# Will this change to a Trainium2 kernel pass its check?

The kernel runs 3 model parts in a row (stable3, qwenmoe, mobilellm) on the 8 cores of one Trainium2 chip. It is written with Tile and Bass and kept as a source tree under src/, which a build step joins into one file. The check builds it, runs it in the instruction-level simulator with the race detector on, and compares the outputs with a reference. The source before the change passes.

## The change

~~~diff
--- a/src/common/arena.py
+++ b/src/common/arena.py
@@ -5,8 +5,8 @@
     "tab32": ([128, WIDTH], F32), "tab16": ([128, WIDTH], BF16), "place": ([128, 4, 96], BF16), "minus_half": ([128, 12], F32),
     "stat": ([128, 64], F32), "x_all": ([96, 2560], BF16), "vec_in": ([10, 512], BF16), "rows": ([4, 864], BF16), "gates_in": ([96, 3], BF16), "vec1f": ([128, 2, 20], F32),
     "hid1": ([128, 7, 96], BF16), "y0": ([128, 512], BF16), "gain2": ([128, 512], BF16), "gates": ([128, 3, 96], F32),
-    "hid2": ([128, 12, 96], BF16), "part_a": ([96, 1152], BF16), "part_o": ([96, 1408], BF16),
-    "got_a": ([96, 1152], BF16), "got_o": ([96, 1408], BF16), "y1a": ([96, 384], BF16), "y1b": ([64, 448], BF16), "y0r": ([32, 512], BF16),
+    "hid2": ([128, 12, 96], BF16), "part2": ([96, 2048], BF16), "part_o": ([96, 512], BF16),
+    "got2": ([96, 2048], BF16), "got_o": ([96, 512], BF16), "y1a": ([96, 384], BF16), "y1b": ([64, 448], BF16), "y0r": ([32, 512], BF16),
     "xt": ([128, 2, 48], BF16), "xg": ([128, 2, 48], BF16), "sq3": ([128, 2, 48], F32), "ga": ([128, 2], F32), "turn": ([128, 128], BF16),
     "gm": ([128, 2], F32), "qk": ([128, 384], BF16), "v_new": ([32, 384], BF16), "qt": ([128, 3, 4, 6], BF16),
     "p": ([108, 193], F32), "pb": ([108, 193], BF16), "pt": ([96, 2, 108], BF16), "dg": ([108, 108], BF16), "pn": ([6, 108], BF16),
--- a/src/common/exchange.py
+++ b/src/common/exchange.py
@@ -3,8 +3,9 @@
 from concourse.replica_groups import get_cc_xor_peer_info
 from src.common.kit import CORES, F32
 LANDINGS = {
-    "y0 parts": ("got1",), "h2": ("ht2",), "y0 rows": ("out0",), "y1 parts": ("gotf",), "qkv parts": ("gq",), "mix": ("mt_all",),
-    "h4": ("h4a", "h4b", "ss_all"), "mlp parts": ("got4",), "row parts": ("got_a", "got_o"), "y2 rows": ("out2",), "rest rows": ("out0r", "out1"),
+    "y0 parts": ("got1",), "h2": ("ht2",), "y1 parts": ("gotf",), "qkv parts": ("gq",), "y1 row parts": ("got2",), "mix": ("mt_all",),
+    "rows": ("out0", "out1"), "h4": ("h4a", "h4b", "ss_all"), "rest parts": ("got_o",), "mlp parts": ("got4",), "rest rows": ("out0r",),
+    "y2 rows": ("out2",),
 }
 class Exchange:
     def __init__(self, kit):
@@ -22,17 +23,16 @@
         return self
     def broadcast(self, dst, src, **pattern):
         return self.cc.remote_dma_broadcast_einops(dst, src, remote_sem=self.came, **pattern)
-    def expect(self, count):
-        self.cc.wait_inc(self.came, count, acquire=[t[:] for t in self.tensors])
-    def rows_to_owners(self, *pairs):
+    def expect(self, count, hold=False):
+        self.cc.wait_inc(self.came, count, acquire=[t[:] for t in self.tensors], block_collective=hold)
+    def rows_to_owners(self, dst, src):
         n = 0
-        for dst, src in pairs:
-            for half in range(2):
-                rows = slice(48 * half, 48 * half + 48)
-                n += self.broadcast(dst[rows, :], src[rows, :], rearrange="R (S t) n -> S (R t) n", sizes={"t": 6})
+        for half in range(2):
+            rows = slice(48 * half, 48 * half + 48)
+            n += self.broadcast(dst[rows, :], src[rows, :], rearrange="R (S t) n -> S (R t) n", sizes={"t": 6})
         self.expect(n)
-    def features_to_owners(self, dst, src, width):
-        self.expect(self.broadcast(dst[:], src[0:48, :], rearrange="R q (S n) -> S q R n", sizes={"n": width}))
+    def features_to_owners(self, dst, src, width, hold=False):
+        self.expect(self.broadcast(dst[:], src[0:48, 0:CORES * width], rearrange="R q (S n) -> S q R n", sizes={"n": width}), hold)
     def sequences_to_owners(self, dst, src):
         self.expect(self.broadcast(dst[:].bitcast(F32), src[:].bitcast(F32), rearrange="R (S t) n -> S (R t) n", sizes={"t": 6}))
     def slots_to_all(self, dst, src):
@@ -49,10 +49,12 @@
             peer = get_cc_xor_peer_info(arm.logical, rank, node_id_4=arm.node_id_4)
             to = {"rid": peer.peer_routing_id, "pnc": peer.peer_pid, "write_sem": self.came.sem}
             moves = [([bass.Src(src)], [bass.Dst(place(rank), **to)]) for place, src in pieces]
-            self.cc.remote_dma_fused([bass.RemoteDMATransfer(pieces=moves, dma_engine_mask=peer.peer_dma_mask)])
+            engines = [e for e in range(16) if peer.peer_dma_mask >> e & 1]
+            hands = [moves[i::len(engines)] for i in range(min(len(engines), len(moves)))]
+            self.cc.remote_dma_fused([bass.RemoteDMATransfer(pieces=hand, dma_engine_mask=1 << e) for e, hand in zip(engines, hands)])
             if rank == 0:
                 come = [get_cc_xor_peer_info(arm.logical + r, r, node_id_4=arm.node_id_4).peer_dma_mask for r in range(CORES)]
-                self.expect(sum(bin(m).count("1") for m in come))
+                self.expect(sum(min(bin(m).count("1"), len(moves)) for m in come))
 def row_pieces(out, src, blocks, width, first=0):
     def place(half, n):
         return lambda r: out[48 * half + 6 * r:48 * half + 6 * r + 6, first + width * n:first + width * n + width]
--- a/src/common/outputs.py
+++ b/src/common/outputs.py
@@ -1,22 +1,14 @@
 from src.common.lines import section
-BANKS = {"y1a": 5, "y1b": 6, "y0r": 7}
-ROWS = {"y1a": (3, 384, "got_a", 0), "y0r": (1, 512, "got_o", 0), "y1b": (2, 448, "got_o", 512)}
-def rows(kit):
-    nc, mem, pe, dve, act = kit.nc, kit.mem, kit.lines["pe"], kit.lines["dve"], kit.lines["act"]
-    with section(kit, "rows") as sec:
-        for n, (name, (blocks, width, got, first)) in enumerate(ROWS.items()):
-            ps = mem.bank[BANKS[name]]
-            for c in range(blocks):
-                at = first + width * c
-                mm = nc.tensor.matmul(ps[32 * c:32 * c + 32, 0:width], lhsT=kit.c16["fold12"][:96, :], rhs=mem[got][:, at:at + width],
-                                      start=True, stop=True, tile_position=(0, 32 * c))
-            folded = pe.inc(mm)
-            eng, line, copy = ((nc.vector, dve, nc.vector.tensor_copy), (nc.scalar, act, nc.scalar.copy))[n % 2]
-            pe.wait(eng, folded)
-            line.inc(copy(out=mem[name][:], in_=ps[:32 * blocks, 0:width]))
-        for line in (dve, act):
-            for name in (*ROWS, "got_a", "got_o", "tab16"):
-                sec.ends(line, line.total, mem[name])
-            for b in BANKS.values():
-                sec.ends(line, line.total, mem.bank[b])
+def rows(kit, name, got, first, blocks, width, bank):
+    nc, mem, pe, dve = kit.nc, kit.mem, kit.lines["pe"], kit.lines["dve"]
+    with section(kit, f"rows_{name}") as sec:
+        ps = mem.bank[bank]
+        for n in range(blocks):
+            at = first + width * n
+            mm = nc.tensor.matmul(ps[32 * n:32 * n + 32, 0:width], lhsT=kit.c16["fold12"][:96, :], rhs=mem[got][:, at:at + width],
+                                  start=True, stop=True, tile_position=(0, 32 * n))
+        pe.wait(nc.vector, pe.inc(mm))
+        done = dve.inc(nc.vector.tensor_copy(out=mem[name][:], in_=ps[:32 * blocks, 0:width]))
+        for t in (mem[name], mem[got], mem["tab16"], ps):
+            sec.ends(dve, done, t)
 
--- a/src/common/stream.py
+++ b/src/common/stream.py
@@ -11,12 +11,16 @@
     tensor: object = None
     ready: int = 0
     line: object = None
+    rank: int = 0
     after: int = -1
     dmas: list = field(default_factory=list)
 class Stream:
-    def __init__(self, kit, loads):
+    def __init__(self, kit, loads, late):
         self.kit, self.loads, self.issued, self.released = kit, loads, 0, 0
         self.by_name = {ld.name: ld for ld in loads}
+        self.order = [ld for ld in loads if ld.name not in late] + [self.by_name[n] for n in late]
+        for i, ld in enumerate(self.order):
+            ld.rank = i
         self.lines = [Line(kit.tc, f"load{i}") for i in range(SEMS)]
         for line in self.lines:
             kit.lines[line.name] = line
@@ -29,8 +33,10 @@
             if at + n > RING:
                 at = 0
             ld.tensor = self.kit.mem.put(f"w{i}", ld.shape, BF16, self.kit.mem.ring_at + at)
-            over = [k for k, (a, b) in enumerate(spans) if a < at + n and at < b]
-            ld.after = max([i - SEMS] + over)
+            over = [self.loads[k].rank for k, (a, b) in enumerate(spans) if a < at + n and at < b]
+            if i >= SEMS:
+                over.append(self.loads[i - SEMS].rank)
+            ld.after = max(over, default=-1)
             spans.append((at, at + n))
             at += n
             ld.line, ld.dmas = self.lines[i % SEMS], ld.pieces(ld.tensor)
@@ -56,16 +62,17 @@
         ld.line.wait(engine, ld.ready)
         return ld.tensor
     def free(self, inst, name):
-        assert self.loads[self.released].name == name, (name, self.loads[self.released].name)
+        assert self.order[self.released].name == name, (name, self.order[self.released].name)
         self.released += 1
         self.freed.inc(inst)
     def count_of(self, name):
-        return self.loads.index(self.by_name[name]) + 1
+        return self.by_name[name].rank + 1
     def begin(self):
         self.first = self.released, self.issued
     def ends(self, sec):
         for i in range(self.first[0], self.released):
-            sec.ends(self.freed, i + 1, self.loads[i].tensor)
-        for ld in self.loads[max(self.released, self.first[1]):self.issued]:
-            sec.ends(ld.line, ld.ready, ld.tensor)
+            sec.ends(self.freed, i + 1, self.order[i].tensor)
+        for ld in self.loads[self.first[1]:self.issued]:
+            if ld.rank >= self.released:
+                sec.ends(ld.line, ld.ready, ld.tensor)
 
--- a/src/mobilellm/config.py
+++ b/src/mobilellm/config.py
@@ -9,8 +9,9 @@
 HID = 3
 ROWS_MINE = [(0, 128), (128, 16)]
 PROJECT = (0, 1, 2, 3, 4)
-XT, SQ, SPARE = 7, 6, 5
-KEY_FLIP = (5, 6)
+XT, SQ = 7, 7
+SPARE = 4
+KEY_FLIP = (0, 1)
 def loads_project(ins):
     def pieces(t):
         out = []
--- a/src/mobilellm/mlp.py
+++ b/src/mobilellm/mlp.py
@@ -13,7 +13,7 @@
     rstd = pool.inc(nc.gpsimd.tensor_tensor(out=st[:48, 51:52], in0=st[:48, 50:51], in1=mem["minus_half"][:48, 0:1], op=ALU.pow))
     pool.wait(nc.vector, rstd)
     return dve.inc(nc.vector.tensor_scalar(out=mem["rdiag"][:], in0=kit.c32["ident"][:48, 0:48], scalar1=st[:48, 51:52], scalar2=None, op0=ALU.mult))
-def run(kit):
+def run(kit, upto):
     nc, mem, stream = kit.nc, kit.mem, kit.stream
     pe, act, dve, freed = (kit.lines[n] for n in ("pe", "act", "dve", "freed"))
     r3 = mem["r4"][:].rearrange("p (o t) -> p o t", o=1).broadcast_to([128, HID, 48])
@@ -26,6 +26,8 @@
                     h = mem["h4a"][:, k, :] if k < 8 else mem["h4b"][:]
                     mm = nc.tensor.matmul(mem.bank[b][:, 48 * m:48 * m + 48], lhsT=w[:, k, 128 * m:128 * m + 128], rhs=h,
                                           start=k == 0, stop=k == TILES - 1)
+                    if m == k == 0 and name == "gate":
+                        stream.issue(upto, hold=(pe, pe.inc(mm)))
             stream.free(mm, f"mo_{name}")
             if name == "gate":
                 dve.wait(nc.tensor, diag)
@@ -61,6 +63,6 @@
         for line in (dve, act):
             for name in ("h4a", "h4b", "ss_all", "stat", "minus_half", "rdiag", "r4", "gate4", "up4", "silu4", "hid4", "part4", "gain2", "tab16", "tab32"):
                 sec.ends(line, line.total, mem[name])
-            for b in (GATE, UP, SUM, SCALE, SPARE, *DOWN):
+            for b in (GATE, UP, SUM, SCALE, *DOWN):
                 sec.ends(line, line.total, mem.bank[b])
 
--- a/src/mobilellm/project.py
+++ b/src/mobilellm/project.py
@@ -56,6 +56,6 @@
         for line in (act, dve):
             for name in ("gotf", "xt", "xg", "sq3", "pq", "ga", "gain2", "tab16", "tab32"):
                 sec.ends(line, line.total, mem[name])
-            for b in (*PROJECT, SQ, XT, SPARE):
+            for b in (*PROJECT, XT):
                 sec.ends(line, line.total, mem.bank[b])
 
--- a/src/qwenmoe/config.py
+++ b/src/qwenmoe/config.py
@@ -24,13 +24,13 @@
     return out
 def loads_down(ins, part, cols):
     first, end = cols[0][0], cols[-1][0] + cols[-1][1]
-    cut = {"a": 640, "b": 512}[part]
+    cuts = {"a": ((0, end - first),), "b": ((0, 512), (512, end - first))}[part]
     out = []
     for e in range(EXPERTS):
         w = matrix(ins, "down", e)[:, first:end]
         main, tail = w[0:256].rearrange("(k p) n -> p k n", p=128), w[256:352]
         def pieces(t, main=main, tail=tail):
-            return [(dst[..., a:b], src[..., a:b]) for a, b in ((0, cut), (cut, end - first)) for dst, src in ((t[:, 0:2, :], main), (t[:96, 2, :], tail))]
+            return [(dst[..., a:b], src[..., a:b]) for a, b in cuts for dst, src in ((t[:, 0:2, :], main), (t[:96, 2, :], tail))]
         out.append(Load(f"qw_down_{part}{e}", [128, 3, end - first], pieces))
     return out
 
--- a/src/qwenmoe/experts.py
+++ b/src/qwenmoe/experts.py
@@ -3,7 +3,6 @@
 def matmuls(kit, e, free):
     nc, mem, stream = kit.nc, kit.mem, kit.stream
     ht = mem["ht2"][:].rearrange("p r (k u t) -> p k u r t", k=16, u=2)
-    began = None
     for name, bank in (("gate", GATE[e % 2]), ("up", UP[e % 2])):
         for line, count in free:
             line.wait(nc.tensor, count)
@@ -17,10 +16,8 @@
                         mm = nc.tensor.matmul(mem.bank[bank][:rows, 96 * m:96 * m + 96], lhsT=w[:, c % STEP, at:at + rows],
                                               rhs=ht[:, J * c + j], start=c == 0 and j == 0 and m == 0,
                                               stop=c == CHUNKS - 1 and j == J - 1, skip_group_check=True)
-                        began = began or kit.lines["pe"].inc(mm)
             stream.free(mm, load)
         free = []
-    return began
 def hidden(kit, e, silu_read, tmp_read):
     nc, mem = kit.nc, kit.mem
     act, dve, freed = kit.lines["act"], kit.lines["dve"], kit.lines["freed"]
--- a/src/qwenmoe/layer.py
+++ b/src/qwenmoe/layer.py
@@ -7,20 +7,19 @@
     with section(kit, "qwenmoe") as sec:
         for name in ("sparse", "kt"):
             sec.ends(lines["pool"], lines["pool"].inc(nc.gpsimd.memset(mem[name][:], 0.0)), mem[name])
+        kit.stream.issue(upto)
         down.seed(kit, DOWN_A, A)
         read, hid = [(0, lines["dve"].entry)] * 2, [lines["dve"].entry]
         for e in range(EXPERTS):
-            began = experts.matmuls(kit, e, [] if e < 2 else [(lines["act"], read[e][0]), (lines["dve"], read[e][1])])
-            if e == 0:
-                kit.stream.issue(upto, hold=(lines["pe"], began))
+            experts.matmuls(kit, e, [] if e < 2 else [(lines["act"], read[e][0]), (lines["dve"], read[e][1])])
             silu, done, shown = experts.hidden(kit, e, read[e][1], hid[e])
             read.append((silu, done))
             hid.append(shown)
         done = down.matmuls(kit, "a", DOWN_A, A, hid[1:])
-        counts = down.store(kit, "a", DOWN_A, A, done, mem["part_a"], 0)
-        warm(kit, 7, 6)
+        counts = down.store(kit, "a", DOWN_A, A, done, mem["part2"], 0)
+        warm(kit, 7, 2)
         for line, count in counts.items():
-            for name in ("ht2", "silu2", "tmp2", "hid2", "gates", "part_a", "place", "y0"):
+            for name in ("ht2", "silu2", "tmp2", "hid2", "gates", "part2", "place", "y0"):
                 sec.ends(line, count, mem[name])
             for b in range(7):
                 sec.ends(line, count, mem.bank[b])
@@ -39,9 +38,9 @@
     mem = kit.mem
     with section(kit, "qw_rest_end") as sec:
         done = down.matmuls(kit, "b", DOWN_B, B, experts=(2, 3))
-        counts = down.store(kit, "b", DOWN_B, B, done, mem["part_o"], 512)
+        counts = down.store(kit, "b", DOWN_B, B, done, mem["part2"], 1152)
         for line, count in counts.items():
-            for name in ("hid2", "part_o"):
+            for name in ("hid2", "part2"):
                 sec.ends(line, count, mem[name])
             for b in DOWN_B:
                 sec.ends(line, count, mem.bank[b])
--- a/src/schedule.py
+++ b/src/schedule.py
@@ -17,50 +17,54 @@
 def loads(ins):
     b = qwenmoe_config.loads_down(ins, "b", qwenmoe_config.B)
     return (stable3_config.loads(ins) + qwenmoe_config.loads_in(ins) + qwenmoe_config.loads_down(ins, "a", qwenmoe_config.A)
-            + mobilellm_config.loads_project(ins) + mobilellm_config.loads_past(ins, "k") + mobilellm_config.loads_past(ins, "v")
-            + b[:2] + mobilellm_config.loads_out(ins) + b[2:] + stable3_rest.loads(ins) + mobilellm_config.loads_mlp(ins))
+            + b[:2] + mobilellm_config.loads_project(ins) + mobilellm_config.loads_past(ins, "k") + b[2:]
+            + mobilellm_config.loads_past(ins, "v") + stable3_rest.loads(ins) + mobilellm_config.loads_out(ins) + mobilellm_config.loads_mlp(ins))
+LATE = []
 def run(tc, ins, outs):
     kit = Kit(tc, ins, outs)
     mem = kit.mem = Arena(kit.nc)
     kit.lines = {name: Line(tc, name) for name in ("xin", "tab", "vin", "small", "place", "pe", "act", "dve", "pool")}
     with mem.stack, tc.manual_schedule(engines={EngineType.Pool, EngineType.SP}), Exchange(kit) as x:
-        kit.stream = Stream(kit, loads(ins))
+        kit.stream = Stream(kit, loads(ins), LATE)
         consts.embed(kit)
         first_layer(kit, mem, x)
         second_layer(kit, mem, x)
         third_layer(kit, mem, x)
 def first_layer(kit, mem, x):
-    stable3.run(kit, "qw_up11")
-    x.at("y0 parts").rows_to_owners((mem["got1"], mem["part1"]))
+    stable3.run(kit, "qw_up31")
+    x.at("y0 parts").rows_to_owners(mem["got1"], mem["part1"])
 def second_layer(kit, mem, x):
     vectors.spread(kit)
     head.run(kit)
     x.at("h2").slots_to_all(mem["ht2"], mem["h2t"])
     qwenmoe.run(kit, "mo_k")
-    x.at("y1 parts").features_to_owners(mem["gotf"], mem["part_a"], MINE)
+    x.at("y1 parts").features_to_owners(mem["gotf"], mem["part2"], MINE)
+    qwenmoe.rest_begin(kit)
 def third_layer(kit, mem, x):
     nc, outs = kit.nc, kit.outs
-    project.run(kit, "qw_down_b1")
+    project.run(kit, "mo_v")
     x.at("qkv parts").sequences_to_owners(mem["gq"], mem["pq"])
-    x.at("y0 rows").to_rank0(row_pieces(mem["out0"], mem["y0"], 4, 512))
     keys.run(kit)
+    qwenmoe.rest_end(kit)
     attend.run(kit, "mo_gate")
+    x.at("y1 row parts").rows_to_owners(mem["got2"], mem["part2"])
     x.at("mix").slots_to_all(mem["mt_all"], mem["mt"])
-    qwenmoe.rest_begin(kit)
+    stable3_rest.run(kit)
+    out.run(kit, "mo_up")
+    x.at("h4").mine_to_all(mem["h4a"], mem["h4b"], mem["pay"], mem["ss_row"], mem["ss_all"])
+    outputs.rows(kit, "y1a", "got2", 0, 3, 384, 5)
+    outputs.rows(kit, "y1b", "got2", 1152, 2, 448, 6)
+    mlp.run(kit, "mo_down")
+    x.at("rest parts").rows_to_owners(mem["got_o"], mem["part_o"])
+    x.at("rows").to_rank0(row_pieces(mem["out0"], mem["y0"], 4, 512) + row_pieces(mem["out1"], mem["y1a"], 3, 384)
+                          + row_pieces(mem["out1"], mem["y1b"], 2, 448, 1152))
     nc.sync.dma_start(out=outs[0][:, 0:2048], in_=mem["out0"][:])
-    out.run(kit, "mo_down")
-    x.at("h4").mine_to_all(mem["h4a"], mem["h4b"], mem["pay"], mem["ss_row"], mem["ss_all"])
-    qwenmoe.rest_end(kit)
-    stable3_rest.run(kit)
-    x.at("row parts").rows_to_owners((mem["got_a"], mem["part_a"]), (mem["got_o"], mem["part_o"]))
-    mlp.run(kit)
+    nc.sync.dma_start(out=outs[1][:, :], in_=mem["out1"][:])
     x.at("mlp parts").features_to_owners(mem["got4"], mem["part4"], MINE)
-    outputs.rows(kit)
-    x.at("rest rows").to_rank0(row_pieces(mem["out1"], mem["y1a"], 3, 384) + row_pieces(mem["out1"], mem["y1b"], 2, 448, 1152)
-                               + row_pieces(mem["out0r"], mem["y0r"], 1, 512))
+    outputs.rows(kit, "y0r", "got_o", 0, 1, 512, 6)
+    x.at("rest rows").to_rank0(row_pieces(mem["out0r"], mem["y0r"], 1, 512))
     finish.run(kit)
     x.at("y2 rows").to_rank0([(lambda r: mem["out2"][:, MINE * r:MINE * r + MINE], mem["y2"][:])])
-    nc.sync.dma_start(out=outs[1][:, :], in_=mem["out1"][:])
     nc.sync.dma_start(out=outs[0][:, 2048:], in_=mem["out0r"][:])
     nc.sync.dma_start(out=outs[2][:, :], in_=mem["out2"][:])
 
--- a/src/stable3/config.py
+++ b/src/stable3/config.py
@@ -18,7 +18,7 @@
     wd = ins["stable3_w_down"]
     for d in range(3):
         src = wd[256 * d:256 * d + 256, 0:MAIN].rearrange("(k p) n -> p k n", p=128)
-        out.append(Load(f"st_down{d}", [128, PER_LOAD, MAIN], lambda t, src=src: [(t[..., a:a + 1024], src[..., a:a + 1024]) for a in (0, 1024)]))
-    out.append(Load("st_down3", [96, 1, MAIN], lambda t: [(t[:, 0, a:a + 1024], wd[768:864, a:a + 1024]) for a in (0, 1024)]))
+        out.append(Load(f"st_down{d}", [128, PER_LOAD, MAIN], lambda t, src=src: [(t[:], src)]))
+    out.append(Load("st_down3", [96, 1, MAIN], lambda t: [(t[:, 0, :], wd[768:864, 0:MAIN])]))
     return out
 
--- a/src/stable3/rest.py
+++ b/src/stable3/rest.py
@@ -17,7 +17,7 @@
             mm = nc.tensor.matmul(ps, lhsT=mem["hid1"][:HID[i], i, :], rhs=w[:HID[i], i, :], start=False, stop=i == 6)
         stream.free(mm, "st_rest")
         freed.wait(nc.vector, stream.count_of("st_rest"))
-        done = dve.inc(nc.vector.tensor_copy(out=mem["part_o"][:, 0:512], in_=ps))
+        done = dve.inc(nc.vector.tensor_copy(out=mem["part_o"][:], in_=ps))
         for name in ("x_all", "hid1", "tab16", "part_o"):
             sec.ends(dve, done, mem[name])
         sec.ends(dve, done, mem.bank[BANK])
~~~

## Review

The change reorders loads, sections, exchanges and banks. This read of src/common/arena.py asks where each tile is placed, how large the ring is, and which tiles share bytes.

~~~text
$ cat -n src/common/arena.py | sed -n '1,80p'
1	from contextlib import ExitStack
2	from src.common.consts import WIDTH
3	from src.common.kit import BF16, F32
4	FIXED = {
5	    "tab32": ([128, WIDTH], F32), "tab16": ([128, WIDTH], BF16), "place": ([128, 4, 96], BF16), "minus_half": ([128, 12], F32),
6	    "stat": ([128, 64], F32), "x_all": ([96, 2560], BF16), "vec_in": ([10, 512], BF16), "rows": ([4, 864], BF16), "gates_in": ([96, 3], BF16), "vec1f": ([128, 2, 20], F32),
7	    "hid1": ([128, 7, 96], BF16), "y0": ([128, 512], BF16), "gain2": ([128, 512], BF16), "gates": ([128, 3, 96], F32),
8	    "hid2": ([128, 12, 96], BF16), "part_a": ([96, 1152], BF16), "part_o": ([96, 1408], BF16),
9	    "got_a": ([96, 1152], BF16), "got_o": ([96, 1408], BF16), "y1a": ([96, 384], BF16), "y1b": ([64, 448], BF16), "y0r": ([32, 512], BF16),
10	    "xt": ([128, 2, 48], BF16), "xg": ([128, 2, 48], BF16), "sq3": ([128, 2, 48], F32), "ga": ([128, 2], F32), "turn": ([128, 128], BF16),
11	    "gm": ([128, 2], F32), "qk": ([128, 384], BF16), "v_new": ([32, 384], BF16), "qt": ([128, 3, 4, 6], BF16),
12	    "p": ([108, 193], F32), "pb": ([108, 193], BF16), "pt": ([96, 2, 108], BF16), "dg": ([108, 108], BF16), "pn": ([6, 108], BF16),
13	    "mt": ([128, 9, 6], BF16), "mt_all": ([128, 8, 54], BF16), "x2": ([128, 2, 48], F32), "sq4": ([128, 2, 48], F32), "pay": ([128, 2, 48], BF16),
14	    "ss_row": ([1, 48], F32), "ss_all": ([8, 48], F32), "h4a": ([128, 8, 48], BF16), "h4b": ([128, 48], BF16), "rdiag": ([48, 48], F32),
15	    "r4": ([128, 48], F32), "gate4": ([128, 144], F32), "up4": ([128, 144], F32), "silu4": ([128, 144], F32), "hid4": ([128, 3, 48], BF16),
16	    "part4": ([48, 1152], BF16), "got4": ([48, 8, 144], BF16), "y2": ([48, 144], BF16), "out2": ([48, 1152], BF16),
17	    "got1": ([96, 2048], BF16), "ht2": ([128, 8, 192], BF16), "gotf": ([48, 8, 144], BF16), "gq": ([48, 1922], BF16),
18	    "out0": ([96, 2048], BF16), "out0r": ([96, 512], BF16), "out1": ([96, 2048], BF16),
19	}
20	ZONES = {
21	    "low": {
22	        "z1": (0, [96, 2560], BF16), "ht1": (5120, [128, 20, 96], BF16), "silu1": (8960, [128, 672], F32), "part1": (11648, [96, 2048], BF16),
23	        "kt": (0, [128, 18, 194], BF16), "sparse": (7008, [128, 18 * 134], BF16), "pq": (11840, [48, 1922], BF16), 
24	    },
25	    "high": {
26	        "h2": (0, [128, 512], BF16), "h2t": (1024, [128, 16, 12], BF16), "turn_parts": (1408, [128, 2, 128], F32), "sq2": (2432, [128, 512], F32),
27	        "place32": (4480, [128, 4, 96], F32),
28	        "silu2": (0, [128, 2, 288], F32), "tmp2": (2304, [128, 288], F32),
29	    },
30	}
31	RING = 112 * 1024
32	def size_of(shape, dtype):
33	    n = 4 if dtype == F32 else 2
34	    for d in shape[1:]:
35	        n *= d
36	    return -(-n // 32) * 32
37	class Arena:
38	    def __init__(self, nc):
39	        self.nc, self.stack, self.t = nc, ExitStack(), {}
40	        self.start = -(-nc.sbuf_base // 32) * 32
41	        at = 0
42	        for name, (shape, dtype) in FIXED.items():
43	            self.put(name, shape, dtype, at)
44	            at += size_of(shape, dtype)
45	        for uses in ZONES.values():
46	            for name, (offset, shape, dtype) in uses.items():
47	                self.put(name, shape, dtype, at + offset)
48	            at += max(offset + size_of(shape, dtype) for offset, shape, dtype in uses.values())
49	        self.ring_at = at
50	        self.total = at + RING
51	        self.fence = self.stack.enter_context(nc.sbuf_tensor("arena", [128, self.total // 2], BF16))
52	        self.bank = [self.stack.enter_context(nc.psum_tensor(f"bank{i}", [128, 512], F32)) for i in range(8)]
53	    def put(self, name, shape, dtype, at):
54	        self.t[name] = self.nc.alloc_sbuf_tensor_at(name, shape, dtype, offset=self.start + at)
55	        return self.t[name]
56	    def __getitem__(self, name):
57	        return self.t[name]
~~~

FIXED, ZONES and the ring of 112 KiB are placed in order at lines 41 to 50 of arena.py: part_a plus part_o hold 1152 + 1408 columns, and part2 plus part_o hold 2048 + 512, so the sums are equal. This read of src/common/stream.py asks how loads are issued, which semaphores and waits they take, and what after decides for the ring.

~~~text
$ cat -n src/common/stream.py | sed -n '1,75p'
1	from dataclasses import dataclass, field
2	from src.common.arena import RING, size_of
3	from src.common.kit import BF16
4	from src.common.lines import Line
5	SEMS = 16
6	@dataclass
7	class Load:
8	    name: str
9	    shape: list
10	    pieces: object
11	    tensor: object = None
12	    ready: int = 0
13	    line: object = None
14	    after: int = -1
15	    dmas: list = field(default_factory=list)
16	class Stream:
17	    def __init__(self, kit, loads):
18	        self.kit, self.loads, self.issued, self.released = kit, loads, 0, 0
19	        self.by_name = {ld.name: ld for ld in loads}
20	        self.lines = [Line(kit.tc, f"load{i}") for i in range(SEMS)]
21	        for line in self.lines:
22	            kit.lines[line.name] = line
23	        self.freed = kit.lines["freed"] = Line(kit.tc, "freed")
24	        self.plan()
25	    def plan(self):
26	        at, spans, counts = 0, [], [0] * SEMS
27	        for i, ld in enumerate(self.loads):
28	            n = size_of(ld.shape, BF16)
29	            if at + n > RING:
30	                at = 0
31	            ld.tensor = self.kit.mem.put(f"w{i}", ld.shape, BF16, self.kit.mem.ring_at + at)
32	            over = [k for k, (a, b) in enumerate(spans) if a < at + n and at < b]
33	            ld.after = max([i - SEMS] + over)
34	            spans.append((at, at + n))
35	            at += n
36	            ld.line, ld.dmas = self.lines[i % SEMS], ld.pieces(ld.tensor)
37	            counts[i % SEMS] += 16 * len(ld.dmas)
38	            ld.ready = counts[i % SEMS]
39	        for i in range(1, len(self.loads)):
40	            self.loads[i].after = max(self.loads[i].after, self.loads[i - 1].after)
41	    def issue(self, upto, hold=None):
42	        sync = self.kit.nc.sync
43	        if hold:
44	            hold[0].wait(sync, hold[1])
45	        last = self.loads.index(self.by_name[upto])
46	        while self.issued <= last:
47	            ld = self.loads[self.issued]
48	            if ld.after >= 0:
49	                self.freed.wait(sync, ld.after + 1)
50	            for dst, src in ld.dmas:
51	                count = ld.line.inc(sync.dma_start(out=dst, in_=src), 16)
52	            assert count == ld.ready
53	            self.issued += 1
54	    def wait(self, engine, name):
55	        ld = self.by_name[name]
56	        ld.line.wait(engine, ld.ready)
57	        return ld.tensor
58	    def free(self, inst, name):
59	        assert self.loads[self.released].name == name, (name, self.loads[self.released].name)
60	        self.released += 1
61	        self.freed.inc(inst)
62	    def count_of(self, name):
63	        return self.loads.index(self.by_name[name]) + 1
64	    def begin(self):
65	        self.first = self.released, self.issued
66	    def ends(self, sec):
67	        for i in range(self.first[0], self.released):
68	            sec.ends(self.freed, i + 1, self.loads[i].tensor)
69	        for ld in self.loads[max(self.released, self.first[1]):self.issued]:
70	            sec.ends(ld.line, ld.ready, ld.tensor)
~~~

The schedule has LATE empty after the change, so order equals loads and rank equals index; lines 27 to 40 of stream.py then give the same after rule as before. This read of src/common/exchange.py asks how sends, counts and acquire holds are made.

~~~text
$ cat -n src/common/exchange.py | sed -n '1,75p'
1	import concourse.bass as bass
2	from concourse.engine_type import EngineType
3	from concourse.replica_groups import get_cc_xor_peer_info
4	from src.common.kit import CORES, F32
5	LANDINGS = {
6	    "y0 parts": ("got1",), "h2": ("ht2",), "y0 rows": ("out0",), "y1 parts": ("gotf",), "qkv parts": ("gq",), "mix": ("mt_all",),
7	    "h4": ("h4a", "h4b", "ss_all"), "mlp parts": ("got4",), "row parts": ("got_a", "got_o"), "y2 rows": ("out2",), "rest rows": ("out0r", "out1"),
8	}
9	class Exchange:
10	    def __init__(self, kit):
11	        self.kit, self.mem = kit, kit.mem
12	        names = dict.fromkeys(t for ts in LANDINGS.values() for t in ts)
13	        self.opened = kit.tc.collective(replica_groups=[list(range(CORES))], shared_outs=[kit.mem[t][:] for t in names], sems=len(LANDINGS))
14	    def __enter__(self):
15	        self.cc = self.opened.__enter__()
16	        self.sem = dict(zip(LANDINGS, self.cc.sems))
17	        return self
18	    def __exit__(self, *what):
19	        return self.opened.__exit__(*what)
20	    def at(self, name):
21	        self.came, self.tensors = self.sem[name], [self.mem[t] for t in LANDINGS[name]]
22	        return self
23	    def broadcast(self, dst, src, **pattern):
24	        return self.cc.remote_dma_broadcast_einops(dst, src, remote_sem=self.came, **pattern)
25	    def expect(self, count):
26	        self.cc.wait_inc(self.came, count, acquire=[t[:] for t in self.tensors])
27	    def rows_to_owners(self, *pairs):
28	        n = 0
29	        for dst, src in pairs:
30	            for half in range(2):
31	                rows = slice(48 * half, 48 * half + 48)
32	                n += self.broadcast(dst[rows, :], src[rows, :], rearrange="R (S t) n -> S (R t) n", sizes={"t": 6})
33	        self.expect(n)
34	    def features_to_owners(self, dst, src, width):
35	        self.expect(self.broadcast(dst[:], src[0:48, :], rearrange="R q (S n) -> S q R n", sizes={"n": width}))
36	    def sequences_to_owners(self, dst, src):
37	        self.expect(self.broadcast(dst[:].bitcast(F32), src[:].bitcast(F32), rearrange="R (S t) n -> S (R t) n", sizes={"t": 6}))
38	    def slots_to_all(self, dst, src):
39	        flat = src[:] if len(src.shape) == 2 else src[:].rearrange("p k t -> p (k t)")
40	        self.expect(self.broadcast(dst[:], flat, repeat="R p f -> S p R f"))
41	    def mine_to_all(self, slots, stack, pay, row, rows):
42	        n = self.broadcast(slots[:], pay[:, 0, :], repeat="R p f -> S p R f")
43	        n += self.broadcast(stack[:], pay[:16, 1, :], repeat="R q f -> S (R q) f")
44	        n += self.broadcast(rows[:], row[:], repeat="R o f -> S (R o) f")
45	        self.expect(n)
46	    def to_rank0(self, pieces):
47	        for arm in self.kit.tc.SwitchCoreId([EngineType.Pool], n=128):
48	            rank = arm.logical % CORES
49	            peer = get_cc_xor_peer_info(arm.logical, rank, node_id_4=arm.node_id_4)
50	            to = {"rid": peer.peer_routing_id, "pnc": peer.peer_pid, "write_sem": self.came.sem}
51	            moves = [([bass.Src(src)], [bass.Dst(place(rank), **to)]) for place, src in pieces]
52	            self.cc.remote_dma_fused([bass.RemoteDMATransfer(pieces=moves, dma_engine_mask=peer.peer_dma_mask)])
53	            if rank == 0:
54	                come = [get_cc_xor_peer_info(arm.logical + r, r, node_id_4=arm.node_id_4).peer_dma_mask for r in range(CORES)]
55	                self.expect(sum(bin(m).count("1") for m in come))
56	def row_pieces(out, src, blocks, width, first=0):
57	    def place(half, n):
58	        return lambda r: out[48 * half + 6 * r:48 * half + 6 * r + 6, first + width * n:first + width * n + width]
59	    return [(place(half, n), src[32 * n + 6 * half:32 * n + 6 * half + 6, 0:width]) for n in range(blocks) for half in range(2)]
~~~

This read of src/qwenmoe/layer.py asks what sections the rest_begin and rest_end parts open, and which banks they name.

~~~text
$ cat -n src/qwenmoe/layer.py | sed -n '1,60p'
1	from src.common.lines import section
2	from src.common.warm import warm
3	from src.qwenmoe import down, experts
4	from src.qwenmoe.config import A, B, DOWN_A, DOWN_B, EXPERTS
5	def run(kit, upto):
6	    nc, mem, lines = kit.nc, kit.mem, kit.lines
7	    with section(kit, "qwenmoe") as sec:
8	        for name in ("sparse", "kt"):
9	            sec.ends(lines["pool"], lines["pool"].inc(nc.gpsimd.memset(mem[name][:], 0.0)), mem[name])
10	        down.seed(kit, DOWN_A, A)
11	        read, hid = [(0, lines["dve"].entry)] * 2, [lines["dve"].entry]
12	        for e in range(EXPERTS):
13	            began = experts.matmuls(kit, e, [] if e < 2 else [(lines["act"], read[e][0]), (lines["dve"], read[e][1])])
14	            if e == 0:
15	                kit.stream.issue(upto, hold=(lines["pe"], began))
16	            silu, done, shown = experts.hidden(kit, e, read[e][1], hid[e])
17	            read.append((silu, done))
18	            hid.append(shown)
19	        done = down.matmuls(kit, "a", DOWN_A, A, hid[1:])
20	        counts = down.store(kit, "a", DOWN_A, A, done, mem["part_a"], 0)
21	        warm(kit, 7, 6)
22	        for line, count in counts.items():
23	            for name in ("ht2", "silu2", "tmp2", "hid2", "gates", "part_a", "place", "y0"):
24	                sec.ends(line, count, mem[name])
25	            for b in range(7):
26	                sec.ends(line, count, mem.bank[b])
27	        for t in (mem["gain2"], mem["tab16"], mem.bank[7]):
28	            sec.ends(lines["act"], lines["act"].total, t)
29	def rest_begin(kit):
30	    mem, freed = kit.mem, kit.lines["freed"]
31	    with section(kit, "qw_rest_begin") as sec:
32	        down.seed(kit, DOWN_B, B)
33	        down.matmuls(kit, "b", DOWN_B, B, experts=(0, 1))
34	        for name in ("hid2", "place", "y0"):
35	            sec.ends(freed, freed.total, mem[name])
36	        for b in DOWN_B:
37	            sec.ends(freed, freed.total, mem.bank[b])
38	def rest_end(kit):
39	    mem = kit.mem
40	    with section(kit, "qw_rest_end") as sec:
41	        done = down.matmuls(kit, "b", DOWN_B, B, experts=(2, 3))
42	        counts = down.store(kit, "b", DOWN_B, B, done, mem["part_o"], 512)
43	        for line, count in counts.items():
44	            for name in ("hid2", "part_o"):
45	                sec.ends(line, count, mem[name])
46	            for b in DOWN_B:
47	                sec.ends(line, count, mem.bank[b])
~~~

This read of src/qwenmoe/down.py asks how the down products are seeded, which loads they free and which engines copy their banks out.

~~~text
$ cat -n src/qwenmoe/down.py | sed -n '1,70p'
1	from src.qwenmoe.config import EXPERTS, HID
2	def pieces(cols):
3	    out = []
4	    for i, (first, width) in enumerate(cols):
5	        a = first
6	        while a < first + width:
7	            end = min(first + width, (a // 512 + 1) * 512)
8	            out.append((i, a - first, a // 512, a % 512, end - a))
9	            a = end
10	    return out
11	def seed(kit, banks, cols):
12	    nc, mem = kit.nc, kit.mem
13	    seen = set()
14	    for i, at, n, src, width in pieces(cols):
15	        nc.tensor.matmul(mem.bank[banks[i]][:96, at:at + width], lhsT=mem["place"][:, n, :], rhs=mem["y0"][:, src:src + width],
16	                         start=i not in seen, stop=False, skip_group_check=True)
17	        seen.add(i)
18	def matmuls(kit, part, banks, cols, hid_ready=None, experts=range(EXPERTS)):
19	    nc, mem, pe, stream = kit.nc, kit.mem, kit.lines["pe"], kit.stream
20	    base, done = cols[0][0], []
21	    for e in experts:
22	        load = f"qw_down_{part}{e}"
23	        w = stream.wait(nc.tensor, load)
24	        if hid_ready:
25	            kit.lines["dve"].wait(nc.tensor, hid_ready[e])
26	        last = e == EXPERTS - 1
27	        order = [(m, i) for i in range(len(cols)) for m in range(3)] if last else [(m, i) for m in range(3) for i in range(len(cols))]
28	        for m, i in order:
29	            first, width = cols[i]
30	            mm = nc.tensor.matmul(mem.bank[banks[i]][:96, 0:width], lhsT=mem["hid2"][:HID[m], 3 * e + m, :],
31	                                  rhs=w[:HID[m], m, first - base:first - base + width], start=False, stop=last and m == 2, skip_group_check=True)
32	            if last and m == 2 and i < len(cols) - 1:
33	                done.append(pe.inc(mm))
34	        stream.free(mm, load)
35	    return done
36	def store(kit, part, banks, cols, done, dst, at):
37	    nc, mem = kit.nc, kit.mem
38	    base = cols[0][0]
39	    counts = {}
40	    for i, (first, width) in enumerate(cols):
41	        eng, line, op = ((nc.vector, kit.lines["dve"], nc.vector.tensor_copy), (nc.scalar, kit.lines["act"], nc.scalar.copy))[i % 2]
42	        if i < len(cols) - 1:
43	            kit.lines["pe"].wait(eng, done[i])
44	        else:
45	            kit.lines["freed"].wait(eng, kit.stream.count_of(f"qw_down_{part}3"))
46	        a = at + first - base
47	        counts[line] = line.inc(op(out=dst[:, a:a + width], in_=mem.bank[banks[i]][:96, 0:width]))
48	    return counts
~~~

layer.py lines 31 to 47 keep the DOWN_B banks in open accumulation from rest_begin to rest_end, now across project and keys. This read of src/qwenmoe/config.py asks for the DOWN_A and DOWN_B banks, columns and load shapes.

~~~text
$ cat -n src/qwenmoe/config.py | sed -n '1,40p'
1	from src.common.stream import Load
2	D, F = 2048, 352
3	EXPERTS = 4
4	J = 2
5	TILES = 16
6	CHUNKS = TILES // J
7	HID = [128, 128, 96]
8	GATE, UP = (0, 2), (1, 3)
9	HALVES = 2
10	STEP = CHUNKS // HALVES
11	A = [(0, 384), (384, 384), (768, 384)]
12	B = [(1152, 448), (1600, 448)]
13	DOWN_A, DOWN_B = (4, 5, 6), (5, 6)
14	def matrix(ins, name, e):
15	    return ins[f"qwenmoe_w_{name}"][e] if e < 3 else ins[f"qwenmoe_w_s{name[0]}"]
16	def loads_in(ins):
17	    out = []
18	    for e in range(EXPERTS):
19	        for name in ("gate", "up"):
20	            w = matrix(ins, name, e).rearrange("(c p j) n -> p c (j n)", p=128, j=J)
21	            for h in range(HALVES):
22	                src = w[:, STEP * h:STEP * h + STEP]
23	                out.append(Load(f"qw_{name}{e}{h}", [128, STEP, J * F], lambda t, src=src: [(t[:], src)]))
24	    return out
25	def loads_down(ins, part, cols):
26	    first, end = cols[0][0], cols[-1][0] + cols[-1][1]
27	    cut = {"a": 640, "b": 512}[part]
28	    out = []
29	    for e in range(EXPERTS):
30	        w = matrix(ins, "down", e)[:, first:end]
31	        main, tail = w[0:256].rearrange("(k p) n -> p k n", p=128), w[256:352]
32	        def pieces(t, main=main, tail=tail):
33	            return [(dst[..., a:b], src[..., a:b]) for a, b in ((0, cut), (cut, end - first)) for dst, src in ((t[:, 0:2, :], main), (t[:96, 2, :], tail))]
34	        out.append(Load(f"qw_down_{part}{e}", [128, 3, end - first], pieces))
35	    return out
~~~

This read of src/mobilellm/config.py asks for the bank constants of project and keys, and the names and shapes of the loads mo_k, mo_v, mo_gate and mo_up.

~~~text
$ cat -n src/mobilellm/config.py | sed -n '1,70p'
1	from src.common.stream import Load
2	D, MINE = 1152, 144
3	SEQ, GROUPS, HEADS, E = 6, 6, 3, 64
4	PAIRS = SEQ * GROUPS // 2
5	PITCH = 134
6	KEYS = 193
7	NEW = 96
8	TILES = 9
9	HID = 3
10	ROWS_MINE = [(0, 128), (128, 16)]
11	PROJECT = (0, 1, 2, 3, 4)
12	XT, SQ, SPARE = 7, 6, 5
13	KEY_FLIP = (5, 6)
14	def loads_project(ins):
15	    def pieces(t):
16	        out = []
17	        for i, (first, rows) in enumerate(ROWS_MINE):
18	            at = 0
19	            for name, width in (("q", D), ("k", 384), ("v", 384)):
20	                out.append((t[:rows, i, at:at + width], ins[f"mobilellm_w_{name}"][first:first + rows, :]))
21	                at += width
22	        return out
23	    return [Load("mo_qkv", [128, 2, 1920], pieces)]
24	def loads_past(ins, name):
25	    src = ins[f"mobilellm_{name}_past"].rearrange("b g (p h) e -> p (b g) (h e)", h=2)
26	    return [Load(f"mo_{name}", [96, 36, 128], lambda t: [(t[:], src)])]
27	def loads_out(ins):
28	    src = ins["mobilellm_w_o"].rearrange("(k p) n -> p k n", p=128)
29	    return [Load("mo_o", [128, TILES, MINE], lambda t: [(t[:], src)])]
30	def loads_mlp(ins):
31	    out = []
32	    for name in ("gate", "up"):
33	        w = ins[f"mobilellm_w_{name}"].rearrange("(r f) n -> r f n", f=MINE)
34	        main, rest = w[:, 0:128].rearrange("r p n -> p r n"), w[:, 128:MINE]
35	        out.append(Load(f"mo_{name}", [128, TILES, 384], lambda t, main=main, rest=rest: [(t[:, 0:8, :], main), (t[:, 8, :], rest)]))
36	    wd = ins["mobilellm_w_down"].rearrange("(k p) n -> p k n", p=128)
37	    return out + [Load("mo_down", [128, HID, D], lambda t: [(t[:], wd)])]
~~~

DOWN_B is banks 5 and 6, and after the change PROJECT is 0 to 4, XT and SQ are both 7, SPARE is 4, KEY_FLIP is 0 and 1. This read of src/mobilellm/project.py asks whether the square sum can overwrite bank 7 before its transposes are read.

~~~text
$ cat -n src/mobilellm/project.py | sed -n '1,62p'
1	from src.common.kit import ALU, F32
2	from src.common.lines import section
3	from src.common.warm import warm
4	from src.mobilellm.config import PROJECT, ROWS_MINE, SPARE, SQ, XT
5	def run(kit, upto):
6	    nc, mem, lines, stream = kit.nc, kit.mem, kit.lines, kit.stream
7	    pe, act, dve = lines["pe"], lines["act"], lines["dve"]
8	    got, xt, xg, sq, pq = mem["gotf"], mem["xt"], mem["xg"], mem["sq3"], mem["pq"]
9	    with section(kit, "mo_project") as sec:
10	        for i, (first, rows) in enumerate(ROWS_MINE):
11	            for r in range(8):
12	                mm = nc.tensor.matmul(mem.bank[XT][:rows, 64 * i:64 * i + 48], lhsT=got[:, r, first:first + rows], rhs=kit.c16["ident"][:48, 0:48],
13	                                      start=r == 0, stop=r == 7)
14	        folded = pe.inc(mm)
15	        stream.issue(upto, hold=(pe, folded))
16	        pe.wait(nc.vector, folded)
17	        for i, (first, rows) in enumerate(ROWS_MINE):
18	            copied = nc.vector.tensor_copy(out=xt[:rows, i, :], in_=mem.bank[XT][:rows, 64 * i:64 * i + 48])
19	        dve.wait(nc.vector, dve.inc(copied))
20	        for i, (first, rows) in enumerate(ROWS_MINE):
21	            scaled = nc.vector.tensor_scalar(out=xg[:rows, i, :], in0=xt[:rows, i, :], scalar1=mem["ga"][:rows, i:i + 1], scalar2=None, op0=ALU.mult)
22	        scaled = dve.inc(scaled)
23	        for i, (first, rows) in enumerate(ROWS_MINE):
24	            squared = nc.vector.tensor_tensor(out=sq[:rows, i, :], in0=xt[:rows, i, :], in1=xt[:rows, i, :], op=ALU.mult)
25	        squared = dve.inc(squared)
26	        warm(kit, SPARE, 3)
27	        w = stream.wait(nc.tensor, "mo_qkv")
28	        dve.wait(nc.tensor, scaled)
29	        done = []
30	        for c, b in enumerate(PROJECT):
31	            if c == 2:
32	                dve.wait(nc.tensor, squared)
33	                for i, (first, rows) in enumerate(ROWS_MINE):
34	                    mm = nc.tensor.matmul(mem.bank[SQ][:48, 0:1], lhsT=sq[:rows, i, :], rhs=kit.c32["ones"][:rows, 0:1], start=i == 0, stop=i == 1)
35	                summed = pe.inc(mm)
36	            for i, (first, rows) in enumerate(ROWS_MINE):
37	                rhs = w[:rows, i, 384 * c:384 * c + 384]
38	                if c < 3:
39	                    rhs = rhs.rearrange("p (g h e) -> p h g e", g=2, h=3)
40	                mm = nc.tensor.matmul(mem.bank[b][:48, 0:384], lhsT=xg[:rows, i, :], rhs=rhs, start=i == 0, stop=i == 1)
41	            if c < 4:
42	                done.append(pe.inc(mm))
43	        stream.free(mm, "mo_qkv")
44	        for c, b in enumerate(PROJECT):
45	            if c == 2:
46	                pe.wait(nc.vector, summed)
47	                nc.vector.tensor_copy(out=pq[:, 1920:1922].bitcast(F32), in_=mem.bank[SQ][:48, 0:1])
48	            eng, line, op = ((nc.vector, dve, nc.vector.tensor_copy), (nc.scalar, act, nc.scalar.copy))[c % 2]
49	            if c < 4:
50	                pe.wait(eng, done[c])
51	            else:
52	                lines["freed"].wait(eng, stream.count_of("mo_qkv"))
53	            last = op(out=pq[:, 384 * c:384 * c + 384], in_=mem.bank[b][:48, 0:384])
54	            if c >= 3:
55	                line.inc(last)
56	        for line in (act, dve):
57	            for name in ("gotf", "xt", "xg", "sq3", "pq", "ga", "gain2", "tab16", "tab32"):
58	                sec.ends(line, line.total, mem[name])
59	            for b in (*PROJECT, SQ, XT, SPARE):
60	                sec.ends(line, line.total, mem.bank[b])
~~~

PE waits for squared before bank 7 is rewritten (project.py line 32). This read of src/mobilellm/keys.py asks which engines fill and read the KEY_FLIP banks, now 0 and 1, and when mo_k is freed.

~~~text
$ cat -n src/mobilellm/keys.py | sed -n '1,50p'
1	from src.common.kit import BF16
2	from src.common.lines import section
3	from src.common.warm import warm
4	from src.mobilellm.config import E, KEY_FLIP, NEW, PAIRS
5	def run(kit):
6	    nc, mem, lines, stream = kit.nc, kit.mem, kit.lines, kit.stream
7	    pe = lines["pe"]
8	    with section(kit, "mo_keys") as sec:
9	        raw = stream.wait(nc.tensor, "mo_k")
10	        copied = []
11	        for n, first in enumerate(range(0, PAIRS, 5)):
12	            pairs = range(first, min(PAIRS, first + 5))
13	            ps = mem.bank[KEY_FLIP[n % 2]][:].bitcast(BF16)
14	            if n >= 2:
15	                copied[n - 2][0].wait(nc.tensor, copied[n - 2][1])
16	            for i in pairs:
17	                for half in range(2):
18	                    at = 192 * (i - first) + 96 * half
19	                    for g in range(2):
20	                        op = nc.tensor.transpose(ps[64 * g:64 * g + 64, at:at + 96], raw[:, 2 * i + g, E * half:E * half + E],
21	                                                 kit.c16["ident"][:96, 0:96], tile_position=(0, 64 * g))
22	            eng, line, copy = ((nc.vector, lines["dve"], nc.vector.tensor_copy), (nc.scalar, lines["act"], nc.scalar.copy))[n % 2]
23	            if i == PAIRS - 1:
24	                stream.free(op, "mo_k")
25	                lines["freed"].wait(eng, stream.count_of("mo_k"))
26	            else:
27	                pe.wait(eng, pe.inc(op))
28	            m = len(pairs)
29	            src = ps[:, 0:192 * m].rearrange("p (i h s) -> p i h s", i=m, h=2)
30	            dst = mem["kt"][:, first:first + m, 0:2 * (NEW + 1)].rearrange("p i (h s) -> p i h s", h=2)[:, :, :, 0:NEW]
31	            copied.append((line, line.inc(copy(out=dst, in_=src))))
32	        warm(kit, 7, 7)
33	        for line in (lines["act"], lines["dve"]):
34	            for name in ("kt", "gain2", "tab16"):
35	                sec.ends(line, line.total, mem[name])
36	            for b in (*KEY_FLIP, 7):
37	                sec.ends(line, line.total, mem.bank[b])
~~~

This read of src/stable3/config.py asks for the shapes of the st loads, from which the ring offsets and the after values follow.

~~~text
$ cat -n src/stable3/config.py | sed -n '1,30p'
1	from src.common.stream import Load
2	D, F = 2560, 864
3	CHUNKS, J = 5, 4
4	TILES = CHUNKS * J
5	HID = [128] * 6 + [96]
6	GATE, UP = (0, 1), (2, 3)
7	FLIP = (4, 5, 6, 7)
8	VEC = 0
9	DOWN = (4, 5, 6, 7)
10	MAIN = 2048
11	PER_LOAD = 2
12	def loads(ins):
13	    out = []
14	    for c in range(CHUNKS):
15	        for name in ("gate", "up"):
16	            w = ins[f"stable3_w_{name}"].rearrange("(c p j) n -> c p (j n)", p=128, j=J)[c]
17	            out.append(Load(f"st_{name}{c}", [128, J * F], lambda t, w=w: [(t[:], w)]))
18	    wd = ins["stable3_w_down"]
19	    for d in range(3):
20	        src = wd[256 * d:256 * d + 256, 0:MAIN].rearrange("(k p) n -> p k n", p=128)
21	        out.append(Load(f"st_down{d}", [128, PER_LOAD, MAIN], lambda t, src=src: [(t[..., a:a + 1024], src[..., a:a + 1024]) for a in (0, 1024)]))
22	    out.append(Load("st_down3", [96, 1, MAIN], lambda t: [(t[:, 0, a:a + 1024], wd[768:864, a:a + 1024]) for a in (0, 1024)]))
23	    return out
~~~

This grep asks where the collective methods of the kernel, wait_inc with block_collective and remote_dma_fused, are declared.

~~~text
$ grep -rnE 'block_collective *[:=]|def (wait_inc|remote_dma_fused|remote_dma_broadcast_einops|collective)\b|class RemoteDMATransfer\b' lib/concourse
(library or docs, not printed)
~~~

tile.py line 734 sets block_collective to False by default, so passing hold as False changes nothing. The grep gave tile.py line 1141 for remote_dma_fused. Does each transfer of a fused send add its own count to the receiver?

~~~text
$ cat -n lib/concourse/tile.py | sed -n '1141,1219p'
(library or docs, not printed)
~~~

By tile.py lines 1156 and 1157, in the docstring of remote_dma_fused, every write_sem among a transfer's incremented ends rises by one for each engine of that transfer's mask, so min(engines, moves) single-engine hands raise what the new expect counts. LANDINGS grows from 11 names to 12. The slot cap and fused-send piece limits stay unread. Does the changed kernel pass the check?

## Verdict

1. The change reorders loads, sections and exchanges, moves banks, merges row parts into part2 and splits rank-0 sends over engines.
2. Banks 5 and 6 stay open from rest_begin to rest_end (layer.py 31-47). Between them project now takes 0-4 and 7, keys 0, 1 and 7: closed.
3. XT and SQ share bank 7. PE waits for squared (project.py 32), which follows both copies on DVE (17-25): closed.
4. Ring: 14 stable3 loads end at 97792, three qwenmoe loads reach 114688, and mo_qkv wraps to 0. Loads up to mo_k (index 37) need frees no later than index 37 - 16 = 21, qw_up11, inside the qwenmoe section; qw_up31 (29) needs 13, st_down3. LATE is empty, so rank equals index. Without the hold, stream.py 48-49 still waits on freed: closed.
5. Frees run b0, b1, mo_qkv, mo_k, b2, b3, as loaded.
6. part2 columns 0:1152 and 1152:2048 match got2 and outputs.rows; 2048 + 512 equals the old 1152 + 1408: closed.
7. block_collective was False already (tile.py 734). Each single-engine hand adds one (tile.py 1156-1157), matching min(engines, moves): closed.
8. The heaviest risk is a limit on 12 slots or on fused pieces; it stays open and is likely harmless. The expected outcome is a pass.

Forecast: passes.

## The check

~~~text
tile_stack_stable3_qwenmoe_mobilellm.py: 30 modules, 1307 lines
Relative error of output 0 in the simulator: 3.066e-03
Relative error of output 1 in the simulator: 4.716e-03
Relative error of output 2 in the simulator: 6.289e-03
1 passed
~~~

## What the pass rests on

The changed kernel passed, with relative errors of 3.066e-03, 4.716e-03 and 6.289e-03. With KEY_FLIP at 0 and 1, the keys section leaves banks 5 and 6 untouched while rest_begin's sums are open; for project the moves of SQ and SPARE do the same. This grep of bass_interp.py asks whether it names a group check or an open accumulation group.

~~~text
$ grep -rnE 'skip_group_check|accumulation group|pending group|group_check|zero_region' lib/concourse/bass_interp.py
(nothing)
~~~

This grep of lib/concourse asks where a group check that could stop the run in keys.py is named.

~~~text
$ grep -rnE 'skip_group_check|def transpose|accumulation group|group_check|is_transpose' lib/concourse
(library or docs, not printed)
~~~

The greps showed no group check named in bass_interp.py, and bass_primitives_rust.pyi line 729 shows a skip_group_check argument in a stub of matmul, without its body, so a refusal there stays open. Does moving KEY_FLIP back onto the open banks spoil output 1?

The KEY_FLIP choice of banks 0 and 1 keeps the key transposes out of banks 5 and 6. There rest_begin has seeded and summed experts 0 and 1, and rest_end adds experts 2 and 3 with start=False (down.py line 31). With KEY_FLIP back at 5 and 6, keys.py overwrites those partial sums between the two sections. No race is expected; rest_end should no longer add onto those partial sums, and down.store should copy the result into part2 from column 1152 on.

~~~diff
--- a/src/mobilellm/config.py
+++ b/src/mobilellm/config.py
@@ -11,7 +11,7 @@
 PROJECT = (0, 1, 2, 3, 4)
 XT, SQ = 7, 7
 SPARE = 4
-KEY_FLIP = (0, 1)
+KEY_FLIP = (5, 6)
 def loads_project(ins):
     def pieces(t):
         out = []
~~~

Wrong values are likely: the build and the run should complete without a race, output 0 should stay near 3.066e-03, and output 1 should fail the comparison with a large relative error, since its columns from 1152 on are likely spoiled.

~~~text
tile_stack_stable3_qwenmoe_mobilellm.py: 30 modules, 1307 lines
Relative error of output 0 in the simulator: 3.066e-03
Relative error of output 1 in the simulator: 5.840e-01
Relative error of output 2 in the simulator: 6.289e-03
E   AssertionError: relative error 5.839942e-01 > 2e-2 in output 1
E   assert 0.5839941832122754 < 0.02
1 failed
~~~

## Why

In src/schedule.py the changed kernel runs rest_begin before project and keys, and rest_end after keys. In between, DOWN_B banks 5 and 6 hold the seed and the partial sums of experts 0 and 1, to which down.py line 31 adds with start=False. In src/mobilellm/config.py the change moves KEY_FLIP to banks 0 and 1, SQ from 6 to 7 and SPARE from 5 to 4. Putting KEY_FLIP alone back to 5 and 6 raised the error of output 1 from 4.716e-03 to 5.840e-01, while outputs 0 and 2 kept theirs. The runs do not isolate the moves of SQ and SPARE, the load order or the split sends. The sums left open in banks 5 and 6 held where no key transposes into those banks fell between rest_begin and rest_end, and failed where they did.

Read before the verdict: src/common/arena.py:1-80, src/common/stream.py:1-75, src/common/exchange.py:1-75, src/qwenmoe/layer.py:1-60, src/qwenmoe/down.py:1-70, src/qwenmoe/config.py:1-40, src/mobilellm/config.py:1-70, src/mobilellm/project.py:1-62, src/mobilellm/keys.py:1-50, src/stable3/config.py:1-30, lib/concourse/tile.py:1141-1219.
